# Will this change to a Trainium2 kernel pass its check?

The kernel runs 3 model parts in a row (beit, qwen317, starcoder3) on the 8 cores of one Trainium2 chip. It is written with Tile and Bass and kept as a source tree under src/, which a build step joins into one file. The check builds it, runs it in the instruction-level simulator with the race detector on, and compares the outputs with a reference. The source before the change passes.

## The change

~~~diff
--- a/src/beit/oproj.py
+++ b/src/beit/oproj.py
@@ -7,9 +7,9 @@
 SEMS = ("o_p", "o_d", "o_a", "o_xb", "h_sent")
 RESIDUAL = 19
 QUARTERS, QUARTER = 4, 256
-REMOTE = ("h_in0", "h_in1", "h_in2", "h_in3")
+REMOTE = ("h_in0", "h_in1")
 HALF = FT // 2
-PIECE = 2
+PIECE = 4
 def pe(k):
     nc, s, ident, mixo, h2 = k.nc.tensor, k.sem, k.sb("ident"), k.sb("b_mixo"), k.sb("b_h2")
     clock.spin(k, 5, 10)
--- a/src/common/counts.py
+++ b/src/common/counts.py
@@ -1,4 +1,4 @@
-SEMS = ("root", "flip", "stat", "sent", "first_sent", "end1", "end2", "end3")
+SEMS = ("root", "flip", "stat", "sent", "first_sent", "end1", "end2", "end3", "end4")
 ROOT_LN1, ROOT_LN2, ROOT_QIN, ROOT_QK, ROOT_QMLP, ROOT_STAR = 0, 5, 6, 8, 10, 12
 STAT_LN1, STAT_LN2, STAT_QMLP, STAT_STAR = 0, 5, 6, 8
 
--- a/src/main.py
+++ b/src/main.py
@@ -17,7 +17,7 @@
 from src.qwen import qkv as q_qkv
 from src.star import mlp as s_mlp
 from src.star import norm as s_norm
-from src.sections import first, second, third
+from src.sections import first, fourth, second, third
 from src.star import plan as s_plan
 ALL = ("core_a", "core_b", "hbm")
 def input_shard_spec():
@@ -31,11 +31,10 @@
 LOCAL = [*stream.names(), *counts.SEMS, *consts.SEMS, *b_load.SEMS, *b_fold.SEMS, *b_ln1.SEMS, *b_attn.SEMS, *b_oproj.SEMS, *b_mlp.SEMS, *b_tail.SEMS,
          *q_load.SEMS, *q_qkv.SEMS, *q_attn.SEMS, *q_oproj.SEMS, *mlp.SEMS, *s_norm.SEMS, *s_mlp.SEMS]
 REMOTE = [*b_attn.REMOTE, *b_oproj.REMOTE, *b_mlp.REMOTE, *b_tail.REMOTE, *q_oproj.REMOTE, *mlp.REMOTE, *s_norm.REMOTE, *s_mlp.REMOTE]
-def store_last(k):
-    for a in range(2):
-        out = k.outs[2][a * 128 : (a + 1) * 128, :].rearrange("(r q) (j c) -> j q r c", q=16, j=8)
-        for j in range(8):
-            k.nc.sync.dma_start(out=out[j], in_=k.sb("y2_sb")[16 * j : 16 * j + 16, a, :, :])
+def store(k, a, queues):
+    out = k.outs[2][a * 128 : (a + 1) * 128, :].rearrange("(r q) (j c) -> j q r c", q=16, j=8)
+    for j in range(8):
+        queues[j % len(queues)].dma_start(out=out[j], in_=k.sb(f"y2_sb{a}")[16 * j : 16 * j + 16, :, :])
 def tile_stack_beit_qwen317_starcoder3_kernel(tc, ins, outs):
     nc = tc.nc
     base = -(-nc.sbuf_base // 32) * 32
@@ -49,8 +48,8 @@
         k.y0_all = nc.dram_tensor("y0_all", [640, 1024], BF)
         k.y1_all = nc.dram_tensor("y1_all", [256, 2048], BF)
         k.sem = sems.take(tc, LOCAL, REMOTE)
-        used = [n for n in plan.tensors if n not in (*second.FIRST_USED, *third.FIRST_USED)]
-        end1, end2, end3 = (k.sem[f"end{n}"] for n in (1, 2, 3))
+        used = [n for n in plan.tensors if n not in (*second.FIRST_USED, *third.FIRST_USED, *fourth.FIRST_USED)]
+        end1, end2, end3, end4 = (k.sem[f"end{n}"] for n in (1, 2, 3, 4))
         rank = nc.sync.partition_id()
         with tc.tile_critical(name="attention", done={(end1, 1): k.memory(used)}):
             first.sp(k)
@@ -67,12 +66,17 @@
         with tc.If(rank == 0):
             nc.sync.dma_start(out=outs[0][:, :], in_=k.y0_all[:, :], max_dma_last_dim=1024)
             nc.sync.dma_start(out=outs[1][:, :], in_=k.y1_all[:, :], max_dma_last_dim=1024)
-        with tc.tile_critical(name="last", done={(end3, 1): k.memory(third.USED)}):
+        early = [n for n in third.USED if n != "y2_sb0"]
+        with tc.tile_critical(name="third", done={(end3, 1): k.memory(early), (end3, 2): [k.sb("y2_sb0")[:]]}):
             third.sp(k)
             third.pe(k)
             third.act(k)
             third.dve(k)
             third.pool(k)
         with tc.If(rank == 0):
-            store_last(k)
+            store(k, 0, [nc.sync])
+        with tc.tile_critical(name="last", done={(end4, 1): k.memory(fourth.USED)}):
+            fourth.run(k)
+        with tc.If(rank == 0):
+            store(k, 1, [nc.sync])
 
--- a/src/qwen/load.py
+++ b/src/qwen/load.py
@@ -2,25 +2,24 @@
 from src.common.kit import MUL
 WQ = BEIT_END
 WGU = WQ + 1
-WGU2 = WGU + 3
-WO = WGU2 + 1
+WO = WGU + 4
 WKV = WO + 1
-WGU3 = WKV + 2
-WDOWN = WGU3 + 2
+WGU2 = WKV + 2
+WDOWN = WGU2 + 2
 END = WDOWN + 6
-GATE_UP = (WGU, WGU + 1, WGU + 2, WGU2, WGU3, WGU3 + 1)
+GATE_UP = (WGU, WGU + 1, WGU + 2, WGU + 3, WGU2, WGU2 + 1)
 SEMS = ("q_small_in",)
 def loads(k):
-    mixed, normed, handed = (("a_in", 80),), (("h_in3", 16),), (("y_in1", 16), ("ss_in1", 16))
+    mixed, normed, handed = (("a_in", 80),), (("h_in1", 16),), (("y_in1", 16), ("ss_in1", 16))
     def projection(name, lo, n, credits):
         return k.sb("q_wqkv")[:, :, lo : lo + n], rows(k, f"qwen317_w_{name}"), credits
     def gate_up(c, n, credits):
         return k.sb("q_wgu")[:, c, n, :, :], rows(k, f"qwen317_w_{('gate', 'up')[n]}")[:, :, c * 256 : (c + 1) * 256], credits
-    out = [projection("q", 0, 256, None), gate_up(0, 0, None), gate_up(0, 1, None), gate_up(1, 0, None), gate_up(1, 1, mixed),
-           (k.sb("q_wo")[:], rows(k, "qwen317_w_o"), mixed), projection("k", 256, 128, mixed), projection("v", 384, 128, mixed),
-           gate_up(2, 0, normed), gate_up(2, 1, normed)]
+    out = [projection("q", 0, 256, None), gate_up(0, 0, None), gate_up(0, 1, None), gate_up(1, 0, mixed), gate_up(1, 1, mixed),
+           (k.sb("q_wo")[:], rows(k, "qwen317_w_o"), mixed), projection("k", 256, 128, normed), projection("v", 384, 128, normed),
+           gate_up(2, 0, normed), gate_up(2, 1, handed)]
     down = rows(k, "qwen317_w_down")
-    out += [(k.sb("q_wdown")[:, m, :], down[:, m, :], handed if m else normed) for m in range(6)]
+    out += [(k.sb("q_wdown")[:, m, :], down[:, m, :], handed) for m in range(6)]
     assert len(out) == END - WQ
     return out
 def small_sp(k):
--- a/src/qwen/qkv.py
+++ b/src/qwen/qkv.py
@@ -27,7 +27,7 @@
         mm.then_inc(s["q_qkv"], 1)
 def root_act(k, a):
     nc, s, small = k.nc.scalar, k.sem, k.sb("q_small")
-    nc.wait_ge(s["h_sent"], 4 * exchange.SENT)
+    nc.wait_ge(s["h_sent"], 2 * exchange.SENT)
     nc.wait_ge(s[f"ss_in{a}"], exchange.LANDED)
     nc.activation(small[:, RS + a : RS + a + 1], k.sb("q_ss_all")[:, a : a + 1], ACT.Sqrt, bias=k.sb("eps6")[:], scale=1.0 / 1024).then_inc(s["root"], 1)
 def root_dve(k, a):
--- /dev/null
+++ b/src/sections/fourth.py
@@ -0,0 +1,15 @@
+from src.common import exchange
+from src.star import mlp as s_mlp
+FIRST_USED = ("y2_sb1",)
+USED = ("spread", "s_recv", "s_res", "s_y2", *FIRST_USED)
+SENDS = {"a_sent": 5, "h_sent": 2, "d_sent": 5, "y_sent": 4, "p_sent": 6, "sent": 4}
+def run(k):
+    s_mlp.sum_pe(k, 1)
+    s_mlp.rows_dve(k, 1)
+    s_mlp.rows_pool(k, 1)
+    sp = k.nc.sync
+    for name, n in SENDS.items():
+        sp.wait_ge(k.sem[name], n * exchange.SENT)
+    exchange.first_waits(k, sp, {"y2_in1": 1}, sent=9)
+    sp.nop().then_inc(k.sem["end4"], 1)
+
--- a/src/sections/third.py
+++ b/src/sections/third.py
@@ -1,16 +1,14 @@
 from src.common import exchange, mlp
 from src.star import mlp as s_mlp
 S = s_mlp.M
-FIRST_USED = ("s_y2", "y2_sb")
+FIRST_USED = ("s_y2", "y2_sb0")
 USED = ("spread", "vecs2", "m_hid", "s_h_all", "s_wup", "s_wdown", "s_part", "s_recv", "s_res", *FIRST_USED)
-SENDS = {"a_sent": 5, "h_sent": 4, "d_sent": 5, "y_sent": 4, "p_sent": 6, "sent": 4}
 def pe(k):
     s_mlp.up_pe(k, 3)
     s_mlp.up_pe(k, 4)
     s_mlp.sum_pe(k, 0)
     s_mlp.up_pe(k, 5)
     mlp.down_pe(k, S, 1)
-    s_mlp.sum_pe(k, 1)
 def act(k):
     for u in (3, 4, 5):
         s_mlp.up_act(k, u)
@@ -18,15 +16,14 @@
 def dve(k):
     s_mlp.rows_dve(k, 0)
     mlp.down_dve(k, S, 1)
-    s_mlp.rows_dve(k, 1)
 def pool(k):
     s_mlp.rows_pool(k, 0)
     mlp.down_pool(k, S, 1)
-    s_mlp.rows_pool(k, 1)
 def sp(k):
     sp = k.nc.sync
-    for name, n in SENDS.items():
-        sp.wait_ge(k.sem[name], n * exchange.SENT)
-    exchange.first_waits(k, sp, {"y2_in": 2}, sent=9)
+    for name, count in (("m_ed", 10), ("m_ea", 10), ("z_y", 1)):
+        sp.wait_ge(k.sem[name], count)
+    sp.nop().then_inc(k.sem["end3"], 1)
+    exchange.first_waits(k, sp, {"y2_in0": 1})
     sp.nop().then_inc(k.sem["end3"], 1)
 
--- a/src/star/load.py
+++ b/src/star/load.py
@@ -11,7 +11,7 @@
     out, up = [], rows(k, "starcoder3_w_up")
     for c in range(CHUNKS):
         at = slice(c * CHUNK, (c + 1) * CHUNK)
-        out.append((k.sb("s_wup")[:, 0:LAST, at], up[:, 0:LAST, at], (("u_m", 4),) if c < 2 else (("h2_in1", 16),)))
+        out.append((k.sb("s_wup")[:, 0:LAST, at], up[:, 0:LAST, at], (("u_m", 4), ("h2_in0", 16))))
     return out
 def loads(k):
     out = [(k.sb("s_wup")[:, LAST, :], rows(k, "starcoder3_w_up")[:, LAST, :], (("x_p", 3),))]
--- a/src/star/mlp.py
+++ b/src/star/mlp.py
@@ -5,7 +5,7 @@
 from src.star import load
 from src.star.config import FT
 SEMS = ("z_b", "z_p", "z_y")
-REMOTE = ("y2_in",)
+REMOTE = ("y2_in0", "y2_in1")
 BLOCK = 384
 class M:
     down, down_load, part, recv = "s_wdown", load.WDOWN, "s_part", "s_recv"
@@ -51,5 +51,5 @@
     nc.tensor_tensor(k.sb("s_y2")[:, a, :], k.bank(3)[:, 0:BLOCK], k.sb("s_res")[:, a, :], ADD).then_inc(s["z_y"], 1)
 def rows_pool(k, a):
     k.nc.gpsimd.wait_ge(k.sem["z_y"], a + 1)
-    exchange.to_first(k, [(lambda rank: k.sb("y2_sb")[:, a, rank, :], k.sb("s_y2")[:, a, :])], "y2_in")
+    exchange.to_first(k, [(lambda rank: k.sb(f"y2_sb{a}")[:, rank, :], k.sb("s_y2")[:, a, :])], f"y2_in{a}")
 
--- a/src/star/plan.py
+++ b/src/star/plan.py
@@ -8,7 +8,7 @@
     recv, end = stack(W2 + 8_192, ("s_recv", (128, 2, 3072), BF), ("s_y2", (128, 2, 384), BF), ("s_t", (128, 2, 256), F32))
     assert end <= W2 + 24_576
     down, _ = stack(W2 + 24_576, ("s_wdown", (128, 6, 3072), BF))
-    outs, end = stack(W2 + 73_728, ("y2_sb", (128, 2, 8, 384), BF))
+    outs, end = stack(W2 + 73_728, ("y2_sb0", (128, 8, 384), BF), ("y2_sb1", (128, 8, 384), BF))
     assert end <= ACTS
     wide, end = stack(ACTS + 16_384, ("s_h_all", (128, 2, 8, 384), BF), ("s_part", (128, 2, 3072), BF))
     assert end == ACTS + 40_960
~~~

## Review

The diff changes o-projection pieces, load credits, the final sections and the y2 stores. It alters PIECE and REMOTE in src/beit/oproj.py. How do PIECE and h_in0 to h_in3 steer the sends and the waits in this file?

~~~text
$ cat -n src/beit/oproj.py | sed -n '1,80p'
1	from src.beit import load
2	from src.beit.config import FT, OWN, TILES
3	from src.common import clock, exchange, stream
4	from src.common.consts import column
5	from src.common.counts import ROOT_LN2, STAT_LN2
6	from src.common.kit import ACT, ADD, MUL, SUB
7	SEMS = ("o_p", "o_d", "o_a", "o_xb", "h_sent")
8	RESIDUAL = 19
9	QUARTERS, QUARTER = 4, 256
10	REMOTE = ("h_in0", "h_in1", "h_in2", "h_in3")
11	HALF = FT // 2
12	PIECE = 2
13	def pe(k):
14	    nc, s, ident, mixo, h2 = k.nc.tensor, k.sem, k.sb("ident"), k.sb("b_mixo"), k.sb("b_h2")
15	    clock.spin(k, 5, 10)
16	    nc.wait_ge(s["a_in"], exchange.LANDED * TILES)
17	    turn(nc, (k.bank_bf(0), k.bank_bf(1)), mixo, ident, s["o_p"])
18	    nc.wait_ge(s["o_d"], 1)
19	    nc.wait_ge(s["o_a"], 1)
20	    for n in range(QUARTERS):
21	        for j in range(FT):
22	            if n == 0 and j % HALF == 0:
23	                stream.landed(k, nc, load.WO + j // HALF)
24	            mm = nc.matmul(quarter(k, n), k.sb("b_mixT")[:, j, :], k.sb("b_wo")[:, j, n * QUARTER : (n + 1) * QUARTER], start=j == 0, stop=j == FT - 1)
25	        mm.then_inc(s["o_p"], 1)
26	    turn(nc, (k.bank_bf(4), k.bank_bf(5)), h2, ident, s["o_p"], ((s["o_d"], 15), (s["o_a"], 2)))
27	    nc.wait_ge(s["o_d"], 12)
28	    for j in range(FT):
29	        t = nc.transpose(k.bank(6 + j // HALF)[:, j % HALF * OWN : (j % HALF + 1) * OWN], k.sb("b_x1")[:, j * 128 : (j + 1) * 128], k.sb("ident32")[0:OWN, 0:OWN])
30	        if j % HALF == HALF - 1:
31	            t.then_inc(s["o_p"], 1)
32	def quarter(k, n):
33	    return k.bank(n)[0:OWN, 0:QUARTER]
34	def residual_pool(k):
35	    nc, s, xb = k.nc.gpsimd, k.sem["o_xb"], k.sb("b_xb")
36	    nc.wait_ge(k.sem["l_ve"], TILES)
37	    for n in range(7):
38	        stream.landed(k, nc, load.SMALL + n)
39	    nc.tensor_tensor(xb[:], k.sb("b_bo")[:], k.sb("b_lsa")[:], MUL).then_inc(s, 1)
40	    nc.wait_ge(s, 1)
41	    nc.tensor_tensor(xb[:], xb[:], k.sb("b_xown")[:], ADD).then_inc(s, 1)
42	def turn(nc, banks, src, ident, done, ready=None):
43	    for j in range(FT):
44	        if ready and j % HALF == 0:
45	            nc.wait_ge(*ready[j // HALF])
46	        t = nc.transpose(banks[j // HALF][:, j % HALF * OWN : (j % HALF + 1) * OWN], src[:, j * 128 : (j + 1) * 128], ident[0:OWN, 0:OWN])
47	        if j % HALF == HALF - 1:
48	            t.then_inc(done, 1)
49	def dve(k):
50	    nc, s, x1, xb = k.nc.vector, k.sem, k.sb("b_x1"), k.sb("b_xb")
51	    bn, mv, rs = k.sb("b_bn")[0:OWN], k.sb("b_mv")[0:OWN], k.sb("b_rs")[0:OWN]
52	    nc.wait_ge(s["o_p"], 1)
53	    nc.tensor_copy(k.sb("b_mixT")[:, 0:HALF, :], k.bank_bf(0)[:, 0 : HALF * OWN].rearrange("p (j t) -> p j t", t=OWN)).then_inc(s["o_d"], 1)
54	    nc.wait_ge(s["o_xb"], 2)
55	    for n in range(QUARTERS):
56	        at = slice(n * QUARTER, (n + 1) * QUARTER)
57	        nc.wait_ge(s["o_p"], 3 + n)
58	        nc.tensor_tensor(x1[:, at], quarter(k, n), k.sb("b_lsa")[:, at], MUL).then_inc(s["o_d"], 1)
59	        nc.wait_ge(s["o_d"], 3 * n + 2)
60	        nc.tensor_tensor(x1[:, at], x1[:, at], xb[:, at], ADD).then_inc(s["o_d"], 1)
61	        nc.wait_ge(s["o_d"], 3 * n + 3)
62	        nc.bn_stats(out=bn[:, n // 2, n % 2, :], in_=x1[:, at]).then_inc(s["o_d"], 1)
63	    nc.wait_ge(s["o_d"], 13)
64	    nc.bn_aggr(out=mv[:, 0, :], in_=bn[:, 0:2, :, :].rearrange("p a b c -> p (a b) c")).then_inc(s["stat"], 1)
65	    nc.wait_ge(s["root"], ROOT_LN2 + 1)
66	    nc.reciprocal(rs[:, 0:1], rs[:, 0:1]).then_inc(s["flip"], 1)
67	    nc.wait_ge(s["flip"], ROOT_LN2 + 1)
68	    nc.scalar_tensor_tensor(rs[:, 1:2], mv[:, 0, 0:1], -1.0, rs[:, 0:1], MUL, MUL).then_inc(s["o_d"], 1)
69	    nc.tensor_scalar(k.sb("b_h2")[:, 0:512], x1[:, 0:512], mv[:, 0, 0:1], rs[:, 0:1], SUB, MUL).then_inc(s["o_d"], 1)
70	    nc.wait_ge(s["o_p"], 7)
71	    for j in range(HALF):
72	        nc.tensor_scalar(k.sb("b_h2T")[:, j, :], k.bank_bf(4)[:, j * OWN : (j + 1) * OWN], column(k, "beit_g_m", j), column(k, "beit_b_m", j), MUL, ADD).then_inc(s["o_d"], 1)
73	    for h in range(2):
74	        nc.wait_ge(s["o_p"], 9 + h)
75	        src = k.bank(6 + h)[:, 0 : HALF * OWN].rearrange("p (j a q) -> p a j q", j=HALF, q=16)
76	        out = k.sb("b_xbT")[:, :, h * HALF : (h + 1) * HALF, :]
77	        for a in range(TILES):
78	            bias = k.sb("b_bdl")[:, h * HALF : (h + 1) * HALF].unsqueeze(2).to_broadcast([128, HALF, 16])
79	            nc.tensor_tensor(out[:, a, :, :], src[:, a, :, :], bias, ADD).then_inc(s["o_d"], 1)
80	def act(k):
~~~

The change's sections call src/common/exchange.py. How do to_first, first_waits, SENT and LANDED count the sends and the arrivals, and on which engine do they issue?

~~~text
$ cat -n src/common/exchange.py | sed -n '1,27p'
1	from concourse.replica_groups import get_dma_mask_from_physical, logical_to_physical_core_id
2	from src.common.kit import CORES
3	LANDED, SENT = 16, 16
4	ENGINES = (16, 16, 16, 16, 8, 8, 8, 8)
5	FIRST = sum(ENGINES)
6	def spread(k, out, src, pattern, landed, sent, **sizes):
7	    k.nc.gpsimd.remote_dma_broadcast_einops(out, src, k.sem[landed], k.sem[sent], repeat=pattern, sizes=sizes or None)
8	def scatter(k, out, src, pattern, landed, sent, **sizes):
9	    k.nc.gpsimd.remote_dma_broadcast_einops(out, src, k.sem[landed], k.sem[sent], rearrange=pattern, sizes=sizes or None)
10	def to_first(k, sends, landed):
11	    for arm in k.nc.gpsimd.switch_core_id(n=128):
12	        rank = arm.logical % CORES
13	        first = logical_to_physical_core_id(arm.logical - rank, arm.node_id_4)
14	        engines = get_dma_mask_from_physical(arm.pa.phys, first)
15	        assert engines.bit_count() == ENGINES[rank], (arm, rank)
16	        for out, src in sends:
17	            k.nc.gpsimd.remote_dma(out(rank), src, k.sem[landed], k.sem["first_sent"], pid=first % CORES, routing_id=arm.pa.rid, dma_engine_mask=engines)
18	def first_waits(k, engine, landed, sent=0):
19	    for arm in engine.switch_core_id(n=128):
20	        rank = arm.logical % CORES
21	        if sent:
22	            engine.wait_ge(k.sem["first_sent"], sent * ENGINES[rank])
23	        if rank == 0:
24	            for name, count in landed.items():
25	                engine.wait_ge(k.sem[name], count * FIRST)
26	        elif not sent:
27	            engine.nop()
~~~

Oproj lines 20 to 32 count quarters apart from PIECE, and exchange line 17 issues the to_first sends on gpsimd. Lines 81 to 97 of oproj were not shown. How do PIECE and h_in enter the sends there?

~~~text
$ cat -n src/beit/oproj.py | sed -n '80,97p'
80	def act(k):
81	    nc, s = k.nc.scalar, k.sem
82	    nc.wait_ge(s["o_p"], 2)
83	    nc.activation(k.sb("b_mixT")[:, HALF:FT, :], k.bank_bf(1)[:, 0 : HALF * OWN].rearrange("p (j t) -> p j t", t=OWN), ACT.Copy).then_inc(s["o_a"], 1)
84	    nc.wait_ge(s["stat"], STAT_LN2 + 1)
85	    nc.activation(k.sb("b_rs")[0:OWN, 0:1], k.sb("b_mv")[0:OWN, 0, 1:2], ACT.Sqrt, bias=k.sb("eps6")[0:OWN]).then_inc(s["root"], 1)
86	    nc.wait_ge(s["o_d"], 14)
87	    nc.activation(k.sb("b_h2")[:, 512:1024], k.sb("b_x1")[:, 512:1024], ACT.Identity, bias=k.sb("b_rs")[0:OWN, 1:2], scale=k.sb("b_rs")[0:OWN, 0:1]).then_inc(s["o_a"], 1)
88	    nc.wait_ge(s["o_p"], 8)
89	    for j in range(HALF):
90	        nc.activation(k.sb("b_h2T")[:, HALF + j, :], k.bank_bf(5)[:, j * OWN : (j + 1) * OWN], ACT.Identity,
91	                      bias=column(k, "beit_b_m", HALF + j), scale=column(k, "beit_g_m", HALF + j)).then_inc(s["o_a"], 1)
92	def pool(k):
93	    for p in range(FT // PIECE):
94	        on_act = p * PIECE // HALF
95	        k.nc.gpsimd.wait_ge(k.sem["o_a" if on_act else "o_d"], (p + 1) * PIECE - HALF + 2 if on_act else 15 + (p + 1) * PIECE)
96	        at = slice(p * PIECE, (p + 1) * PIECE)
97	        exchange.spread(k, k.sb("b_h2T_all")[:, :, at, :], k.sb("b_h2T")[:, at, :], "R p j t -> S p R j t", f"h_in{p}", "h_sent")
~~~

Oproj line 10 names h_in0 to h_in3 as remote semaphores and the change leaves two of them. Which lines of src name h_in, h_sent, PIECE or y2_in, and do any still ask for the dropped ones?

~~~text
$ grep -rnE 'h_in|h_sent|PIECE|y2_in|y2_sb|"z_y"|end3|store_last|WGU|GATE_UP' src
src/qwen/mlp.py:12:        stream.landed(k, nc, load.GATE_UP[2 * c])
src/qwen/mlp.py:13:        stream.landed(k, nc, load.GATE_UP[2 * c + 1])
src/qwen/load.py:4:WGU = WQ + 1
src/qwen/load.py:5:WGU2 = WGU + 3
src/qwen/load.py:6:WO = WGU2 + 1
src/qwen/load.py:8:WGU3 = WKV + 2
src/qwen/load.py:9:WDOWN = WGU3 + 2
src/qwen/load.py:11:GATE_UP = (WGU, WGU + 1, WGU + 2, WGU2, WGU3, WGU3 + 1)
src/qwen/load.py:14:    mixed, normed, handed = (("a_in", 80),), (("h_in3", 16),), (("y_in1", 16), ("ss_in1", 16))
src/qwen/qkv.py:30:    nc.wait_ge(s["h_sent"], 4 * exchange.SENT)
src/main.py:34:def store_last(k):
src/main.py:38:            k.nc.sync.dma_start(out=out[j], in_=k.sb("y2_sb")[16 * j : 16 * j + 16, a, :, :])
src/main.py:53:        end1, end2, end3 = (k.sem[f"end{n}"] for n in (1, 2, 3))
src/main.py:70:        with tc.tile_critical(name="last", done={(end3, 1): k.memory(third.USED)}):
src/main.py:77:            store_last(k)
src/sections/third.py:4:FIRST_USED = ("s_y2", "y2_sb")
src/sections/third.py:6:SENDS = {"a_sent": 5, "h_sent": 4, "d_sent": 5, "y_sent": 4, "p_sent": 6, "sent": 4}
src/sections/third.py:30:    exchange.first_waits(k, sp, {"y2_in": 2}, sent=9)
src/sections/third.py:31:    sp.nop().then_inc(k.sem["end3"], 1)
src/common/counts.py:1:SEMS = ("root", "flip", "stat", "sent", "first_sent", "end1", "end2", "end3")
src/beit/mlp.py:3:from src.beit.oproj import PIECE, RESIDUAL
src/beit/mlp.py:15:    for p in range(FT // PIECE):
src/beit/mlp.py:16:        nc.wait_ge(s[f"h_in{p}"], exchange.LANDED)
src/beit/mlp.py:21:            for j in range(p * PIECE, (p + 1) * PIECE):
src/beit/mlp.py:25:            if p == FT // PIECE - 1:
src/beit/oproj.py:7:SEMS = ("o_p", "o_d", "o_a", "o_xb", "h_sent")
src/beit/oproj.py:10:REMOTE = ("h_in0", "h_in1", "h_in2", "h_in3")
src/beit/oproj.py:12:PIECE = 2
src/beit/oproj.py:93:    for p in range(FT // PIECE):
src/beit/oproj.py:94:        on_act = p * PIECE // HALF
src/beit/oproj.py:95:        k.nc.gpsimd.wait_ge(k.sem["o_a" if on_act else "o_d"], (p + 1) * PIECE - HALF + 2 if on_act else 15 + (p + 1) * PIECE)
src/beit/oproj.py:96:        at = slice(p * PIECE, (p + 1) * PIECE)
src/beit/oproj.py:97:        exchange.spread(k, k.sb("b_h2T_all")[:, :, at, :], k.sb("b_h2T")[:, at, :], "R p j t -> S p R j t", f"h_in{p}", "h_sent")
src/star/mlp.py:7:SEMS = ("z_b", "z_p", "z_y")
src/star/mlp.py:8:REMOTE = ("y2_in",)
src/star/mlp.py:42:    nc.wait_ge(*((s["z_y"], 1) if a else (s["f_d"], 12)))
src/star/mlp.py:51:    nc.tensor_tensor(k.sb("s_y2")[:, a, :], k.bank(3)[:, 0:BLOCK], k.sb("s_res")[:, a, :], ADD).then_inc(s["z_y"], 1)
src/star/mlp.py:53:    k.nc.gpsimd.wait_ge(k.sem["z_y"], a + 1)
src/star/mlp.py:54:    exchange.to_first(k, [(lambda rank: k.sb("y2_sb")[:, a, rank, :], k.sb("s_y2")[:, a, :])], "y2_in")
src/star/plan.py:11:    outs, end = stack(W2 + 73_728, ("y2_sb", (128, 2, 8, 384), BF))
~~~

Exchange lines 18 to 27 wait on first_sent for sent above zero and on rank 0 for the landed counts. How does main frame the critical sections, the used memory and the stores around them?

~~~text
$ cat -n src/main.py | sed -n '20,77p'
20	from src.sections import first, second, third
21	from src.star import plan as s_plan
22	ALL = ("core_a", "core_b", "hbm")
23	def input_shard_spec():
24	    spec = {f"beit_w_{n}": (None, ALL) for n in ("q", "k", "v", "up")}
25	    spec |= {f"beit_b_{n}": (ALL,) for n in ("q", "k", "v", "up")}
26	    spec |= {"beit_pos_bias": (ALL, None), "beit_w_down": (ALL, None)}
27	    spec |= {f"qwen317_w_{n}": (None, ALL) for n in ("q", "k", "v", "gate", "up")}
28	    spec |= {f"qwen317_w_{n}": (ALL, None) for n in ("o", "down")}
29	    spec |= {"starcoder3_w_up": (None, ALL), "starcoder3_b_up": (ALL,), "starcoder3_w_down": (ALL, None)}
30	    return spec
31	LOCAL = [*stream.names(), *counts.SEMS, *consts.SEMS, *b_load.SEMS, *b_fold.SEMS, *b_ln1.SEMS, *b_attn.SEMS, *b_oproj.SEMS, *b_mlp.SEMS, *b_tail.SEMS,
32	         *q_load.SEMS, *q_qkv.SEMS, *q_attn.SEMS, *q_oproj.SEMS, *mlp.SEMS, *s_norm.SEMS, *s_mlp.SEMS]
33	REMOTE = [*b_attn.REMOTE, *b_oproj.REMOTE, *b_mlp.REMOTE, *b_tail.REMOTE, *q_oproj.REMOTE, *mlp.REMOTE, *s_norm.REMOTE, *s_mlp.REMOTE]
34	def store_last(k):
35	    for a in range(2):
36	        out = k.outs[2][a * 128 : (a + 1) * 128, :].rearrange("(r q) (j c) -> j q r c", q=16, j=8)
37	        for j in range(8):
38	            k.nc.sync.dma_start(out=out[j], in_=k.sb("y2_sb")[16 * j : 16 * j + 16, a, :, :])
39	def tile_stack_beit_qwen317_starcoder3_kernel(tc, ins, outs):
40	    nc = tc.nc
41	    base = -(-nc.sbuf_base // 32) * 32
42	    with nc.sbuf_tensor([128, arena.SIZE], mybir.dt.uint8) as slab:
43	        plan = arena.Arena(nc, slab, base, arena.psum_tensor(nc))
44	        rows, end = arena.stack(CONSTS, *consts.rows())
45	        assert end <= W1, end
46	        for part in (rows, b_plan.plan(), q_plan.plan(), s_plan.plan()):
47	            plan.place(part)
48	        k = Kit(tc, ins, outs, plan)
49	        k.y0_all = nc.dram_tensor("y0_all", [640, 1024], BF)
50	        k.y1_all = nc.dram_tensor("y1_all", [256, 2048], BF)
51	        k.sem = sems.take(tc, LOCAL, REMOTE)
52	        used = [n for n in plan.tensors if n not in (*second.FIRST_USED, *third.FIRST_USED)]
53	        end1, end2, end3 = (k.sem[f"end{n}"] for n in (1, 2, 3))
54	        rank = nc.sync.partition_id()
55	        with tc.tile_critical(name="attention", done={(end1, 1): k.memory(used)}):
56	            first.sp(k)
57	            first.pe(k)
58	            first.act(k)
59	            first.dve(k)
60	            first.pool(k)
61	        with tc.tile_critical(name="hidden", done={(end2, 1): k.memory(second.USED), (end2, 2): [k.y0_all[:, :], k.y1_all[:, :]]}):
62	            second.sp(k)
63	            second.pe(k)
64	            second.act(k)
65	            second.dve(k)
66	            second.pool(k)
67	        with tc.If(rank == 0):
68	            nc.sync.dma_start(out=outs[0][:, :], in_=k.y0_all[:, :], max_dma_last_dim=1024)
69	            nc.sync.dma_start(out=outs[1][:, :], in_=k.y1_all[:, :], max_dma_last_dim=1024)
70	        with tc.tile_critical(name="last", done={(end3, 1): k.memory(third.USED)}):
71	            third.sp(k)
72	            third.pe(k)
73	            third.act(k)
74	            third.dve(k)
75	            third.pool(k)
76	        with tc.If(rank == 0):
77	            store_last(k)
~~~

The diff moves sum_pe, rows_dve and rows_pool for tile 1 into a later section. Which semaphores, banks and tiles do these functions in star mlp wait for and write?

~~~text
$ cat -n src/star/mlp.py | sed -n '1,54p'
1	from src.common import exchange, mlp, stream
2	from src.common.consts import column
3	from src.common.kit import ACT, ADD
4	from src.common.mlp import CHUNK, CHUNKS
5	from src.star import load
6	from src.star.config import FT
7	SEMS = ("z_b", "z_p", "z_y")
8	REMOTE = ("y2_in",)
9	BLOCK = 384
10	class M:
11	    down, down_load, part, recv = "s_wdown", load.WDOWN, "s_part", "s_recv"
12	    unit, half, first, chunks, sent = 6, 2, 8, 6, 64
13	    before = 4
14	def up_pe(k, u):
15	    nc, s, a, c, n = k.nc.tensor, k.sem, u // CHUNKS, u % CHUNKS, M.unit + u
16	    if a == 0:
17	        stream.landed(k, nc, load.WUP + c)
18	        stream.landed(k, nc, load.LATE)
19	    if c == 0:
20	        nc.wait_ge(s[f"h3_in{a}"], exchange.LANDED)
21	    nc.wait_ge(s["m_h"], n - 1)
22	    for m in range(2):
23	        for j in range(FT):
24	            w = k.sb("s_wup")[:, j, c * CHUNK + m * 128 : c * CHUNK + m * 128 + 128]
25	            mm = nc.matmul(k.bank(n % 2)[:, m * 128 : (m + 1) * 128], w, k.sb("s_h_all")[:, a, :, j * 16 : (j + 1) * 16], start=j == 0, stop=j == FT - 1)
26	    mm.then_inc(s["m_u"], 1)
27	def up_act(k, u):
28	    nc, s, a, c, n = k.nc.scalar, k.sem, u // CHUNKS, u % CHUNKS, M.unit + u
29	    mlp.free(k, nc, M, u)
30	    nc.wait_ge(s["m_u"], n + 1)
31	    for m in (2 * c, 2 * c + 1):
32	        op = nc.activation(k.sb("m_hid")[:, a, m, :], k.bank(n % 2)[:, m % 2 * 128 : m % 2 * 128 + 128], ACT.Gelu_apprx_tanh, bias=column(k, "starcoder3_b_up", m))
33	    op.then_inc(s["m_h"], 1)
34	def bias_pool(k, a):
35	    nc, s = k.nc.gpsimd, k.sem
36	    stream.landed(k, nc, load.BDOWN)
37	    nc.wait_ge(s["f_rows"], 2 * a + 2)
38	    nc.tensor_tensor(k.sb("s_res")[:, a, :], k.sb("s_xr")[:, a, :], k.sb("s_bd")[:], ADD).then_inc(s["z_b"], 1)
39	def sum_pe(k, a):
40	    nc, s, recv = k.nc.tensor, k.sem, k.sb("s_recv")[:, a, :]
41	    nc.wait_ge(s[f"p_in{2 + a}"], exchange.LANDED)
42	    nc.wait_ge(*((s["z_y"], 1) if a else (s["f_d"], 12)))
43	    for j in range(8):
44	        sel = k.sb("spread")[:, 112 - 16 * j : 240 - 16 * j]
45	        mm = nc.matmul(k.bank(3)[:, 0:BLOCK], sel, recv[:, j * BLOCK : (j + 1) * BLOCK], start=j == 0, stop=j == 7)
46	    mm.then_inc(s["z_p"], 1)
47	def rows_dve(k, a):
48	    nc, s = k.nc.vector, k.sem
49	    nc.wait_ge(s["z_b"], a + 1)
50	    nc.wait_ge(s["z_p"], a + 1)
51	    nc.tensor_tensor(k.sb("s_y2")[:, a, :], k.bank(3)[:, 0:BLOCK], k.sb("s_res")[:, a, :], ADD).then_inc(s["z_y"], 1)
52	def rows_pool(k, a):
53	    k.nc.gpsimd.wait_ge(k.sem["z_y"], a + 1)
54	    exchange.to_first(k, [(lambda rank: k.sb("y2_sb")[:, a, rank, :], k.sb("s_y2")[:, a, :])], "y2_in")
~~~

The diff's SP waits name m_ed and m_ea at 10 each. How does src/common/mlp.py raise these counts, and what do its down functions read and write?

~~~text
$ cat -n src/common/mlp.py | sed -n '1,44p'
1	from src.common import exchange, stream
2	from src.common.kit import ACT, BF
3	CHUNKS, CHUNK = 3, 256
4	SEMS = ("m_u", "m_s", "m_h", "m_d", "m_ed", "m_ea", "p_sent")
5	REMOTE = ("p_in0", "p_in1", "p_in2", "p_in3")
6	ROWS = [("m_hid", (128, 2, 6, 128), BF), ("m_silu", (128, 2, CHUNK), BF)]
7	def free(k, engine, M, u):
8	    if u % CHUNKS == 0 and M.first:
9	        engine.wait_ge(k.sem["m_d"], M.before * (u // CHUNKS + 1))
10	def down_pe(k, M, a):
11	    nc, s = k.nc.tensor, k.sem
12	    nc.wait_ge(s["m_h"], M.unit + CHUNKS * (a + 1))
13	    for c in range(M.chunks):
14	        n = M.first + M.chunks * a + c
15	        if c >= 4:
16	            nc.wait_ge(s["m_ea" if c % 2 else "m_ed"], (n - 4) // 2 + 1)
17	        elif c == 0 and n:
18	            nc.wait_ge(s["m_ed"], n // 2)
19	            nc.wait_ge(s["m_ea"], n // 2)
20	        for m in range(6):
21	            if a == 0 and c == 0:
22	                stream.landed(k, nc, M.down_load + m)
23	            mm = nc.matmul(k.bank(4 + c % 4), k.sb("m_hid")[:, a, m, :], k.sb(M.down)[:, m, c * 512 : (c + 1) * 512], start=m == 0, stop=m == 5)
24	        mm.then_inc(s["m_d"], 1)
25	def down_dve(k, M, a):
26	    empty(k, k.nc.vector, M, a, 0)
27	def down_act(k, M, a):
28	    empty(k, k.nc.scalar, M, a, 1)
29	def empty(k, engine, M, a, odd):
30	    s = k.sem
31	    if M.sent:
32	        engine.wait_ge(s["p_sent"], M.sent)
33	    for c in range(odd, M.chunks, 2):
34	        engine.wait_ge(s["m_d"], M.first + M.chunks * a + c + 1)
35	        out, ps = k.sb(M.part)[:, a, c * 512 : (c + 1) * 512], k.bank(4 + c % 4)
36	        if odd:
37	            engine.activation(out, ps, ACT.Copy).then_inc(s["m_ea"], 1)
38	        else:
39	            engine.tensor_copy(out, ps).then_inc(s["m_ed"], 1)
40	def down_pool(k, M, a):
41	    nc, s, n = k.nc.gpsimd, k.sem, M.first + M.chunks * (a + 1)
42	    nc.wait_ge(s["m_ed"], n // 2)
43	    nc.wait_ge(s["m_ea"], n // 2)
44	    exchange.scatter(k, k.sb(M.recv)[:, a, :], k.sb(M.part)[:, a, :], "R (S q) c -> S (R q) c", f"p_in{M.half + a}", "p_sent")
~~~

The diff weakens a credit of the StarCoder up weights from h2_in1 to h2_in0. What are the loads, credits and indices in src/star/load.py?

~~~text
$ cat -n src/star/load.py | sed -n '1,25p'
1	from src.beit.load import rows
2	from src.common.mlp import CHUNK, CHUNKS
3	from src.qwen.load import END as QWEN_END
4	WUP = QWEN_END
5	LATE = WUP + CHUNKS
6	BDOWN = LATE + 1
7	WDOWN = BDOWN + 1
8	END = WDOWN + 2 * CHUNKS
9	LAST = 23
10	def early(k):
11	    out, up = [], rows(k, "starcoder3_w_up")
12	    for c in range(CHUNKS):
13	        at = slice(c * CHUNK, (c + 1) * CHUNK)
14	        out.append((k.sb("s_wup")[:, 0:LAST, at], up[:, 0:LAST, at], (("u_m", 4),) if c < 2 else (("h2_in1", 16),)))
15	    return out
16	def loads(k):
17	    out = [(k.sb("s_wup")[:, LAST, :], rows(k, "starcoder3_w_up")[:, LAST, :], (("x_p", 3),))]
18	    bias = k.ins["starcoder3_b_down"][:].rearrange("(j c) -> j c", j=8)
19	    out.append((k.sb("s_bd")[:], bias.unsqueeze(1).to_broadcast([8, 16, 384]), None))
20	    down = rows(k, "starcoder3_w_down")
21	    windows = (("m_u", 4), ("p_in0", 16)), (("m_u", 5), ("h3_in0", 16)), (("m_u", 6), ("p_in1", 16))
22	    for m in range(2 * CHUNKS):
23	        out.append((k.sb("s_wdown")[:, m, :], down[:, m, :], windows[m // 2]))
24	    assert len(out) == END - LATE
25	    return out
~~~

The diff places y2_sb0 and y2_sb1 in src/star/plan.py. Which offsets do the StarCoder tiles take, and which of them overlap?

~~~text
$ cat -n src/star/plan.py | sed -n '1,15p'
1	from src.common.arena import stack
2	from src.common.kit import BF, F32
3	from src.common.layout import ACTS, W1, W2
4	def plan():
5	    up, end = stack(W1, ("s_wup", (128, 24, 768), BF), ("s_bd", (128, 384), BF), ("s_res", (128, 2, 384), F32),
6	                    ("s_xa", (128, 256), BF), ("s_xb", (128, 384), BF), ("s_xr", (128, 2, 384), BF))
7	    assert end <= W2
8	    recv, end = stack(W2 + 8_192, ("s_recv", (128, 2, 3072), BF), ("s_y2", (128, 2, 384), BF), ("s_t", (128, 2, 256), F32))
9	    assert end <= W2 + 24_576
10	    down, _ = stack(W2 + 24_576, ("s_wdown", (128, 6, 3072), BF))
11	    outs, end = stack(W2 + 73_728, ("y2_sb", (128, 2, 8, 384), BF))
12	    assert end <= ACTS
13	    wide, end = stack(ACTS + 16_384, ("s_h_all", (128, 2, 8, 384), BF), ("s_part", (128, 2, 3072), BF))
14	    assert end == ACTS + 40_960
15	    return up + recv + down + outs + wide
~~~

Memory that the earlier loads may overwrite lies partly in the Qwen plan. Which offsets do the Qwen tiles take in src/qwen/plan.py?

~~~text
$ cat -n src/qwen/plan.py | sed -n '1,26p'
1	from src.common import mlp
2	from src.common.arena import stack
3	from src.common.kit import BF, F32
4	from src.common.layout import ACTS, TAIL, W1, W2
5	def plan():
6	    weights, end = stack(W2, ("q_wqkv", (128, 16, 512), BF), ("q_wo", (128, 2, 2048), BF), ("q_wgu", (128, 3, 2, 16, 256), BF), ("q_wdown", (128, 6, 2048), BF))
7	    assert end == ACTS
8	    early, end = stack(TAIL, ("q_ss", (16, 2), F32), ("q_ss_all", (128, 2), F32), ("q_cs", (128, 2, 2, 64), BF), ("q_gn", (128, 2, 128), BF))
9	    attn, end = stack(ACTS + 20_480, ("q_un", (128, 2, 512), F32), ("q_rope", (128, 4, 3, 64), F32), ("q_qk", (128, 2, 3, 128), BF), ("q_qkT", (128, 2, 3, 128), BF))
10	    assert end == ACTS + 30_720
11	    attn2, end = stack(ACTS + 34_816, ("q_junk", (128, 3, 128), BF), ("q_v", (128, 2, 128), BF), ("q_p", (128, 2, 2, 256), BF), ("q_pT", (128, 2, 4, 128), BF),
12	                       ("q_small", (128, 64), F32))
13	    assert end <= ACTS + 40_960
14	    attn3, end = stack(ACTS + 45_568, ("b_hg", (128, 2, 256), BF), ("q_mixT", (128, 2, 2, 128), BF))
15	    attn4, end = stack(ACTS + 49_152, ("q_tab", (128, 2, 4, 3, 64), F32))
16	    recv, end = stack(W1 + 35_328, ("q_recv_o", (128, 2, 2048), BF))
17	    assert end == W2
18	    recv2, _ = stack(W2, ("q_recv", (128, 2, 2048), BF))
19	    wide, _ = stack(ACTS, ("q_h_all", (128, 2, 8, 256), BF), ("q_h2_all", (128, 2, 8, 256), BF))
20	    turned = stack(ACTS + 8_192, ("q_hT0", (128, 16, 128), BF))[0] + stack(ACTS + 30_720, ("q_hT1", (128, 16, 128), BF))[0]
21	    part, _ = stack(ACTS, ("q_part", (128, 2, 2048), BF))
22	    acts, end = stack(ACTS + 40_960, ("q_x1T", (128, 2, 256), F32), ("q_h2T", (128, 2, 256), BF), ("q_y1T", (128, 2, 384), BF), ("q_y1", (128, 2, 256), BF),
23	                      *mlp.ROWS, ("r_sq", (128, 2, 256), F32), ("r_g", (128, 2, 384), F32), ("r_tok", (128, 2, 64), F32), ("r_rs", (128, 2, 16), F32),
24	                      ("s_mom", (128, 2, 48), F32), ("s_h", (128, 2, 384), BF))
25	    assert end <= ACTS + 58_880, end - ACTS
26	    return weights + early + attn + attn2 + attn3 + attn4 + recv + recv2 + wide + turned + part + acts
~~~

The shown lines leave these hazards: section hand-over on end3; b_h2T_all pieces in the BEiT MLP; dropped h2_in1 wait; y2_sb1 over q_wdown. Oproj line 97 sends b_h2T pieces under h_in{p}, and src/beit/mlp.py lines 15 to 25 loop over FT // PIECE. Which k-order, start flags and waits does that loop take with PIECE at 4?

~~~text
$ cat -n src/beit/mlp.py | sed -n '1,56p'
1	from src.beit import load
2	from src.beit.config import FT, MT, TILES
3	from src.beit.oproj import PIECE, RESIDUAL
4	from src.common import clock, exchange, stream
5	from src.common.consts import column
6	from src.common.kit import ACT
7	SEMS = ("u_m", "u_g", "d_o", "d_ed", "d_ea", "d_sent")
8	REMOTE = ("d_in0", "d_in1", "d_in2")
9	LOW = 3
10	PAIR = (0, 2, 4, 6, 2)
11	def up_pe(k):
12	    nc, s, h2T = k.nc.tensor, k.sem, k.sb("b_h2T_all")
13	    clock.spin(k, 3, 10)
14	    stream.landed(k, nc, load.WUP)
15	    for p in range(FT // PIECE):
16	        nc.wait_ge(s[f"h_in{p}"], exchange.LANDED)
17	        if p == 0:
18	            nc.wait_ge(s["o_d"], RESIDUAL + 2 * TILES)
19	            nc.wait_ge(s["o_a"], 2 + FT // 2)
20	        for m in range(MT):
21	            for j in range(p * PIECE, (p + 1) * PIECE):
22	                for n, (a0, a1) in enumerate(((0, LOW), (LOW, TILES))):
23	                    rhs = h2T[:, :, j, a0 * 16 : a1 * 16].rearrange("p r (a q) -> p a r q", q=16)
24	                    mm = nc.matmul(k.bank(2 * m + n)[:, 0 : (a1 - a0) * 128], k.sb("b_wup")[:, j, m * 128 : (m + 1) * 128], rhs, start=j == 0, stop=j == FT - 1)
25	            if p == FT // PIECE - 1:
26	                mm.then_inc(s["u_m"], 1)
27	def up_act(k):
28	    nc, s = k.nc.scalar, k.sem
29	    for m in range(MT):
30	        nc.wait_ge(s["u_m"], m + 1)
31	        for n, (a0, a1) in enumerate(((0, LOW), (LOW, TILES))):
32	            nc.activation(k.sb("b_hidT")[:, m, a0 * 128 : a1 * 128], k.bank(2 * m + n)[:, 0 : (a1 - a0) * 128], ACT.Gelu_apprx_tanh,
33	                          bias=column(k, "beit_b_up", m)).then_inc(s["u_g"], 1)
34	def down_pe(k, a):
35	    nc, s = k.nc.tensor, k.sem
36	    if a == 0:
37	        stream.landed(k, nc, load.WDOWN)
38	    if a == TILES - 1:
39	        nc.wait_ge(s["d_ed"], 2)
40	        nc.wait_ge(s["d_ea"], 2)
41	    for n in range(2):
42	        for m in range(MT):
43	            if a == 0 and n == 0:
44	                nc.wait_ge(s["u_g"], 2 * (m + 1))
45	            mm = nc.matmul(k.bank(PAIR[a] + n), k.sb("b_hidT")[:, m, a * 128 : (a + 1) * 128], k.sb("b_wdown")[:, m, n * 512 : (n + 1) * 512], start=m == 0, stop=m == MT - 1)
46	        mm.then_inc(s["d_o"], 1)
47	def down_dve(k, a):
48	    nc, s = k.nc.vector, k.sem
49	    if a == 0:
50	        nc.wait_ge(s["a_sent"], exchange.SENT * TILES)
51	    nc.wait_ge(s["d_o"], 2 * a + 1)
52	    nc.tensor_copy(k.sb("b_part")[:, a, 0:512], k.bank(PAIR[a])).then_inc(s["d_ed"], 1)
53	def down_act(k, a):
54	    nc, s = k.nc.scalar, k.sem
55	    if a == 0:
56	        nc.wait_ge(s["a_sent"], exchange.SENT * TILES)
~~~

In src/beit/mlp.py lines 15 to 26 each PIECE has its h_in wait and start only at j 0, so two pieces fit. Star load line 14 drops the h2_in1 credit for the last chunk. Which lines of src wait for or send h2_in, u_m, x_p, d_sent, y_in1, ss_in1 or first_sent?

~~~text
$ grep -rnE 'h2_in|"u_m"|"x_p"|"x_d"|d_sent|y_in|ss_in|y1_in|y0_in|to_first|first_waits|FIRST_USED' src
src/qwen/mlp.py:15:        nc.wait_ge(s[f"h2_in{a}"], exchange.LANDED)
src/qwen/load.py:14:    mixed, normed, handed = (("a_in", 80),), (("h_in3", 16),), (("y_in1", 16), ("ss_in1", 16))
src/qwen/qkv.py:10:    nc.wait_ge(k.sem[f"y_in{a}"], exchange.LANDED)
src/qwen/qkv.py:31:    nc.wait_ge(s[f"ss_in{a}"], exchange.LANDED)
src/qwen/qkv.py:41:    nc.wait_ge(s["d_sent"], 5 * exchange.SENT)
src/qwen/oproj.py:7:SEMS = ("x_o", "x_ed", "x_ea", "x_p", "x_d", "x_sq")
src/qwen/oproj.py:8:REMOTE = ("o_in0", "o_in1", "h2_in0", "h2_in1")
src/qwen/oproj.py:43:    rows.add_up(k, k.bank(3), k.sb("q_recv_o")[:, a, :], FT).then_inc(s["x_p"], 1)
src/qwen/oproj.py:47:    nc.matmul(k.bank(3)[:, 256:272], k.sb("ones32")[:].to_broadcast([128, 128]), k.sb("r_tok")[:, a, 0:16], start=True, stop=True).then_inc(s["x_p"], 1)
src/qwen/oproj.py:50:    nc.wait_ge(s["x_p"], 2 * a + 1)
src/qwen/oproj.py:52:    nc.tensor_tensor(x1.rearrange("p (n c) -> p n c", n=2), k.bank(3)[:, 0:256].rearrange("p (n c) -> p n c", n=2), y0, ADD).then_inc(s["x_d"], 1)
src/qwen/oproj.py:53:    nc.wait_ge(s["x_d"], 3 * a + 1)
src/qwen/oproj.py:55:    nc.tensor_tensor(rows.tiles(k.sb("r_g")[:, a, 0:256]), rows.tiles(x1), gain, MUL).then_inc(s["x_d"], 1)
src/qwen/oproj.py:60:    nc.wait_ge(s["x_d"], 3 * a + 1)
src/qwen/oproj.py:62:    nc.wait_ge(s["x_p"], 2 * a + 2)
src/qwen/oproj.py:69:    nc.tensor_tensor(rows.tiles(k.sb("q_h2T")[:, a, :]), rows.tiles(k.sb("r_g")[:, a, 0:256]), rows.each_tile(rs, FT), MUL).then_inc(s["x_d"], 1)
src/qwen/oproj.py:71:    k.nc.gpsimd.wait_ge(k.sem["x_d"], 3 * a + 3)
src/qwen/oproj.py:72:    exchange.spread(k, k.sb("q_h2_all")[:, a, :, :], k.sb("q_h2T")[:, a, :], "R p c -> S p R c", f"h2_in{a}", "sent")
src/main.py:52:        used = [n for n in plan.tensors if n not in (*second.FIRST_USED, *third.FIRST_USED)]
src/sections/third.py:4:FIRST_USED = ("s_y2", "y2_sb")
src/sections/third.py:5:USED = ("spread", "vecs2", "m_hid", "s_h_all", "s_wup", "s_wdown", "s_part", "s_recv", "s_res", *FIRST_USED)
src/sections/third.py:6:SENDS = {"a_sent": 5, "h_sent": 4, "d_sent": 5, "y_sent": 4, "p_sent": 6, "sent": 4}
src/sections/third.py:30:    exchange.first_waits(k, sp, {"y2_in": 2}, sent=9)
src/sections/first.py:140:    for name, count in (("x_p", 4), ("t_a", 9), ("root", counts.ROOT_QMLP + 2), ("x_d", 6), ("h2_in0", 16)):
src/sections/second.py:8:FIRST_USED = ("q_recv", "q_y1T", "q_y1", "m_hid", "m_silu", "s_mom", "s_t", "s_h", "s_h_all", "s_wdown", "s_bd", "s_res", "s_part", "s_recv", "s_xa", "s_xb", "s_xr")
src/sections/second.py:9:USED = (*FIRST_USED, "s_wup", "b_y0", "ident", "pick", "ones32", "twos32", "eps5", "eps6", "warm", "vecs2", "q_h2_all", "q_wgu", "q_wdown", "q_part", "q_x1T",
src/sections/second.py:85:    exchange.first_waits(k, sp, {"y0_in": 5, "y1_in": 2})
src/common/exchange.py:10:def to_first(k, sends, landed):
src/common/exchange.py:18:def first_waits(k, engine, landed, sent=0):
src/beit/tail.py:7:REMOTE = ("y_in0", "y_in1", "ss_in0", "ss_in1", "y0_in")
src/beit/tail.py:55:    exchange.spread(k, k.sb("q_h_all")[:, a, :, :], k.sb("b_hg")[:, a, :], "R p t -> S p R t", f"y_in{a}", "y_sent")
src/beit/tail.py:58:    exchange.spread(k, k.sb("q_ss_all")[:, a : a + 1], k.sb("q_ss")[:, a : a + 1], "R q c -> S (R q) c", f"ss_in{a}", "y_sent")
src/beit/tail.py:75:    exchange.to_first(k, [(place(a), k.sb("b_y0")[:, a, :]) for a in range(TILES)], "y0_in")
src/beit/mlp.py:7:SEMS = ("u_m", "u_g", "d_o", "d_ed", "d_ea", "d_sent")
src/beit/mlp.py:26:                mm.then_inc(s["u_m"], 1)
src/beit/mlp.py:30:        nc.wait_ge(s["u_m"], m + 1)
src/beit/mlp.py:62:    exchange.scatter(k, k.sb("b_recv")[:, a, :], k.sb("b_part")[:, a, :], "R (S q) f -> S (R q) f", f"d_in{min(a, 2)}", "d_sent")
src/star/norm.py:7:REMOTE = ("h3_in0", "h3_in1", "y1_in")
src/star/norm.py:57:    exchange.to_first(k, [(place, k.sb("q_y1")[:, a, :])], "y1_in")
src/star/mlp.py:54:    exchange.to_first(k, [(lambda rank: k.sb("y2_sb")[:, a, rank, :], k.sb("s_y2")[:, a, :])], "y2_in")
(42 lines in all)
~~~

The line src/qwen/mlp.py:15 waits h2_in1. Does the check of the changed kernel agree that the closed hazards leave no failure?

## Verdict

1. The change makes the h2 pieces larger (PIECE 2 to 4), delays Qwen loads, loosens the third s_wup credit and splits the last section at end3 and end4.
2. Pieces: oproj line 95 gives o_d 19 and o_a 6, both reached by lines 53 to 91. BEiT mlp lines 15 to 24 wait h_in0 and h_in1. The h_sent waits fall to two sends.
3. Loads: the load order is unchanged and the indices match it.
4. s_wup rows 0 to 22 end at W1+35,328, where q_recv_o starts; u_m 4 follows the BEiT up matmuls. Qwen mlp line 15 still waits h2_in1 before using tile 1.
5. Sections: m_ed and m_ea reach (8+12)/2 = 10. The fourth reads s_recv after p_in3, bank 3 after z_y 1, and writes s_y2[1], apart from s_y2[0] still being sent.
6. y2_sb0 and y2_sb1 replace y2_sb over q_wdown; each send follows p_in2 or p_in3, hence every core's earlier down matmuls. Separate y2_in semaphores keep one tile from meeting the other's count; SP waits 96 each.
7. The heaviest risk, end3 1 releasing memory early, is closed by step 5.

Forecast: passes.

## The check

~~~text
tile_stack_beit_qwen317_starcoder3.py: 37 modules, 1680 lines
Relative error of output 0 in the simulator: 3.366e-03
Relative error of output 1 in the simulator: 4.791e-03
Relative error of output 2 in the simulator: 5.373e-03
1 passed
~~~

## What the pass rests on

The check passed with relative errors of 3.366e-03, 4.791e-03 and 5.373e-03. The pass does not show which wait carries the split. This patch moves the y2_in0 wait from third.py to fourth.py, behind the first store: does the store of y2_sb0 then fail the check, and as what?

The y2_in0 wait at the end of SP in third.py lets end3 reach 2 on rank 0 after the 96 increments of the tile 0 sends from the eight cores. Main's store of y2_sb0 depends on end3 2. With the wait moved into fourth.py, behind that store, end3 2 follows m_ed 10, m_ea 10 and z_y 1 of the own core, which do not show that the rows of other cores arrived. The store should then read y2_sb0 with nothing ordering it after those remote writes.

~~~diff
--- a/src/sections/fourth.py
+++ b/src/sections/fourth.py
@@ -10,6 +10,6 @@
     sp = k.nc.sync
     for name, n in SENDS.items():
         sp.wait_ge(k.sem[name], n * exchange.SENT)
-    exchange.first_waits(k, sp, {"y2_in1": 1}, sent=9)
+    exchange.first_waits(k, sp, {"y2_in0": 1, "y2_in1": 1}, sent=9)
     sp.nop().then_inc(k.sem["end4"], 1)
 
--- a/src/sections/third.py
+++ b/src/sections/third.py
@@ -24,6 +24,5 @@
     for name, count in (("m_ed", 10), ("m_ea", 10), ("z_y", 1)):
         sp.wait_ge(k.sem[name], count)
     sp.nop().then_inc(k.sem["end3"], 1)
-    exchange.first_waits(k, sp, {"y2_in0": 1})
     sp.nop().then_inc(k.sem["end3"], 1)
 
~~~

Data race: the race detector likely reports RaceCondition on y2_sb0 on worker 1, between a remote write from rows_pool and the store's DMA read. A bad read is less likely, since the rows probably land before the down matmuls end.

~~~text
tile_stack_beit_qwen317_starcoder3.py: 37 modules, 1679 lines
E   concourse.bass_interp.WorkerRaceCondition: Worker process crashed during simulation: 1 (exit code 1)
E   Worker 1 raised bass_rust.RaceCondition: Multi-core race on timed_kernel/y2_sb0_211: prior op issued by core 0, current op issued by core 0 (detected on core 0)
E   READ(timed_kernel/y2_sb0_211) without proper synchronization with prior op WRITE(timed_kernel/y2_sb0_211) that updates y2_in0 to 16, but this READ only waited on y2_in0 >= 0. The current op is SDMA packets on HWDGE queue of SP (qSPDynamicHW) engines 0,1,2,3,4,5,6,7,8,9,10,11,12,13,14,15 (#64 on engine 0).
E   Prior Instruction I-4592 :  PL RemoteDMAHostgenTriggerAnt out=[dt.bfloat16@timed_kernel/y2_sb0_211_set:[[3072, 128], [1, 384]]] in=[dt.bfloat16@timed_kernel/s_y2_208_set:[[768, 128], [1, 384]]] local_sem_update=SyncUpdate(sync_type='semaphore', id=111, ant_name='first_sent', update_mode='sem-add-imm', update_value=16, update_reg=None) dma_engine_masks=[65535] alu_ops=[0] n_srcs=[1] n_dsts=[1] dst_core_ids=[4] dst_routing_ids=[0] dst_write_sems=[224] dst_write_sem_names=['y2_in0'] src_core_ids=[256] src_read_sems=[256] src_read_sem_names=['']  layer=timed_kernel
E   Current Instruction I-4846 :  SP DMACopy wait:S[end2]>=1 out=[dt.bfloat16@out_2_set:[[3072, 16], [49152, 8], [1, 384]]] in=[dt.bfloat16@timed_kernel/y2_sb0_211_set:[[3072, 16], [384, 8], [1, 384]]] queue=qSPDynamicHW mode=Copy oob_is_err=True cce_op=AluOpType.bypass single_packet=False ant_dge_precooked=True  update:S[DMAHW2_88]+=16 layer=timed_kernel
E   Prior WRITE AP: PhysicalAccessPattern(ap=[[3072, 128], [1, 384]], offset=0, dtype=dt.bfloat16, dynamic_ap_info=None, memref='timed_kernel/y2_sb0_211', memsetref='timed_kernel/y2_sb0_211_set', shape_register=None, bass_ap=None)
E   Current READ AP: PhysicalAccessPattern(ap=[[3072, 16], [384, 8], [1, 384]], offset=0, dtype=dt.bfloat16, dynamic_ap_info=None, memref='timed_kernel/y2_sb0_211', memsetref='timed_kernel/y2_sb0_211_set', shape_register=None, bass_ap=None)
E   Shadow view of prior WRITE:2015
E   Shadow view of current READ:2033
E   Prior Instruction Traceback:
E     File "test_sim_stack_beit_qwen317_starcoder3.py", line 1161, in test_tile_stack_beit_qwen317_starcoder3
E       _rtest()
E     File "test_sim_stack_beit_qwen317_starcoder3.py", line 867, in test_tile_stack_beit_qwen317_starcoder3
E       _ret = tile_stack_beit_qwen317_starcoder3_kernel(tc, ins, outs)
E     File "src/main.py:75, in tile_stack_beit_qwen317_starcoder3_kernel
E       sections_third__pool(k)
E     File "src/sections/third.py:20, in sections_third__pool
E       star_mlp__rows_pool(k, 0)
E     File "src/star/mlp.py:54, in star_mlp__rows_pool
E       common_exchange__to_first(k, [(lambda rank: k.sb(f"y2_sb{a}")[:, rank, :], k.sb("s_y2")[:, a, :])], f"y2_in{a}")
E     File "src/common/exchange.py:17, in common_exchange__to_first
E       k.nc.gpsimd.remote_dma(out(rank), src, k.sem[landed], k.sem["first_sent"], pid=first % common_kit__CORES, routing_id=arm.pa.rid, dma_engine_mask=engines)
E   Current Instruction Traceback:
E     File "test_sim_stack_beit_qwen317_starcoder3.py", line 1161, in test_tile_stack_beit_qwen317_starcoder3
E       _rtest()
E     File "test_sim_stack_beit_qwen317_starcoder3.py", line 867, in test_tile_stack_beit_qwen317_starcoder3
E       _ret = tile_stack_beit_qwen317_starcoder3_kernel(tc, ins, outs)
E     File "src/main.py:77, in tile_stack_beit_qwen317_starcoder3_kernel
E       store(k, 0, [nc.sync])
E     File "src/main.py:37, in store
E       queues[j % len(queues)].dma_start(out=out[j], in_=k.sb(f"y2_sb{a}")[16 * j : 16 * j + 16, :, :])
E   caused by RuntimeError: in instruction I-4846: OpDebugInfo(OpDebugInfoData { op_name: None, tensorizer_id: None, filename: Some("tile_stack_beit_qwen317_starcoder3.py"), lineno: Some(1635), bass_funcname: Some("store"), kernel_name: Some("test_tile_stack_beit_qwen317_starcoder3:timed_kernel"), 
1 failed
~~~

## Why

In the changed kernel, third.py's SP waits on y2_in0 on rank 0 before it raises end3 the second time; main.py lists y2_sb0 under end3 2, and store(k, 0) follows on nc.sync. The try moved that wait into fourth.py, behind this store. The check then failed with RaceCondition on y2_sb0: the store's read had only waited on y2_in0 >= 0, against a write by rows_pool's remote DMA. The reported write was core 0's own send, so the message does not show one from another core. The runs do not isolate the larger h2 pieces, the load credits, the early end3 value or the separate y2_in1. In these runs, storing StarCoder rows held with SP's rank 0 wait for their arrivals ahead of the store, and raced with tile 0's wait behind it.

Read before the verdict: src/beit/oproj.py:1-80, src/common/exchange.py:1-27, src/beit/oproj.py:80-97, src/main.py:20-77, src/star/mlp.py:1-54, src/common/mlp.py:1-44, src/star/load.py:1-25, src/star/plan.py:1-15, src/qwen/plan.py:1-26, src/beit/mlp.py:1-56.
